# Will this change to a Trainium2 kernel pass its check?

The kernel runs 3 model parts in a row (bertb, ebf, cerebras) on the 8 cores of one Trainium2 chip. It is written with Tile and Bass and kept as a source tree under src/, which a build step joins into one file. The check builds it, runs it in the instruction-level simulator with the race detector on, and compares the outputs with a reference. The source before the change passes.

## The change

~~~diff
--- a/src/bertb/load.py
+++ b/src/bertb/load.py
@@ -1,20 +1,22 @@
 from concourse import bass
 from src.bertb.config import D, SEG0, SEGS, WIN
 from src.bertb.plan import B_DOWN, B_O, PE_OUT
-def first_act(k):
-    for i, name in enumerate("kqv"):
-        w = k.ins[f"bertb_w_{name}"][:, :].rearrange("(k p) n -> p k n", p=128)
-        k.nc.scalar.dma_start(out=k.t["wkqv"][:, i], in_=w).then_inc(k.s.first[f"w{name}"], 16)
+def first(k):
+    nc, s = k.nc, k.s
+    tiles = k.ins["bertb_x"][:, :].rearrange("(t p) d -> p t d", p=128)
+    for engine, names in ((nc.sync, ("x0", "wk", "x2", "x4")), (nc.scalar, ("x1", "wq", "x3", "wv"))):
+        for name in names:
+            if name[0] == "x":
+                part = slice(2 * int(name[1]), 2 * int(name[1]) + 2)
+                out, src = k.t["xs"][:, part, :], tiles[:, part, :]
+            else:
+                out, src = k.t["wkqv"][:, "kqv".index(name[1])], k.ins[f"bertb_w_{name[1]}"][:, :].rearrange("(k p) n -> p k n", p=128)
+            engine.dma_start(out=out, in_=src).then_inc(s.first[name], 16)
 def first_pool(k):
     k.nc.gpsimd.wait_ge(k.s.dve, 1)
     for i, name in enumerate("kqv"):
         b = bass.AP(k.ins[f"bertb_b_{name}"], 0, [[192, 1], [1, 192]])
         k.nc.gpsimd.dma_start(out=k.t["rows0"][0:1, 192 * i : 192 * i + 192], in_=b).then_inc(k.s.first["row"], 16)
-def first_sync(k):
-    nc, s = k.nc, k.s
-    tiles = k.ins["bertb_x"][:, :].rearrange("(t p) d -> p t d", p=128)
-    for i in range(5):
-        nc.sync.dma_start(out=k.t["xs"][:, 2 * i : 2 * i + 2, :], in_=tiles[:, 2 * i : 2 * i + 2, :]).then_inc(s.first[f"x{i}"], 16)
 def rows_sync(k):
     nc, s = k.nc, k.s
     nc.sync.wait_ge(s.dve, 1)
--- a/src/schedule.py
+++ b/src/schedule.py
@@ -41,8 +41,7 @@
         store(tc, outs, dram, t, pid)
 def first_loads(k):
     consts.load_id(k.nc, k.s, k.t)
-    load.first_sync(k)
-    load.first_act(k)
+    load.first(k)
 def bertb(k, pid):
     nc, s, t = k.nc, k.s, k.t
     n = consts.emit(nc, s, Counts(), k.arena, t)
~~~

## Review

The diff merges first_sync and first_act of src/bertb/load.py into one function that splits the x and weight loads over the sync and scalar engines. Which lines in src use the semaphores in s.first, and which call first_sync, first_act or first_pool?

~~~text
$ grep -rnE '\.first\b|first_|"first"|first=|load\.first' src
src/ebf/project.py:30:    nc.tensor.wait_ge(s.first["row1"], 48)
src/ebf/load.py:6:        nc.sync.dma_start(out=pad[:, lo:hi], in_=pb[:, src : src + hi - lo]).then_inc(s.first["pbpad"], 16)
src/ebf/load.py:7:    nc.sync.wait_ge(s.first["pbpad"], 48)
src/ebf/load.py:12:        nc.sync.dma_start(out=k.t["rows1"][0:1, col : col + 768], in_=bass.AP(k.ins[name], 0, [[768, 1], [1, 768]])).then_inc(s.first["row1"], 16)
src/schedule.py:34:            first_loads(k)
src/schedule.py:42:def first_loads(k):
src/schedule.py:44:    load.first_sync(k)
src/schedule.py:45:    load.first_act(k)
src/schedule.py:49:    load.first_pool(k)
src/common/stream.py:37:            nc.sync.dma_start(out=p.tensor[p.third[0]], in_=p.third[1]).then_inc(s.first[p.name], 16)
src/common/stream.py:41:        engine.wait_ge(s.first[p.name], 16)
src/common/consts.py:21:    nc.sync.dma_start(out=t["pid"][0:1], in_=bass.AP(nc.partition_id_tensor, 0, [[1, 1], [1, 1]])).then_inc(s.first["pid"], 16)
src/common/consts.py:35:    nc.vector.wait_ge(s.first["pid"], 16)
src/common/sems.py:27:        first={k: new(f"first_{k}") for k in FIRST},
src/common/vec.py:24:                s.first["vec"], 16
src/common/vec.py:27:    nc.tensor.wait_ge(s.first["vec"], 16 * N_DMA)
src/common/vec.py:28:    nc.tensor.wait_ge(s.first["vec2"], 64)
src/cerebras/fold.py:30:    nc.vector.wait_ge(s.first["row2"], 64)
src/cerebras/load.py:11:            k.nc.sync.dma_start(out=row, in_=k.ins[name][bass.ds(first, 128)].unsqueeze(0)).then_inc(k.s.first["vec2"], 16)
src/cerebras/load.py:20:        nc.sync.dma_start(out=t[0:1, B_V + 128 * i : B_V + 128 * i + 128], in_=ins["cerebras_b_v"][bass.ds(first, 128)].unsqueeze(0)).then_inc(k.s.first["row2"], 16)
src/cerebras/load.py:22:        nc.sync.dma_start(out=t[0:1, col : col + COLS], in_=ins[name][:].unsqueeze(0)).then_inc(k.s.first["row2"], 16)
src/cerebras/load.py:39:    k.nc.sync.dma_start(out=k.t["xs2"][:], in_=rows).then_inc(k.s.first["xs2"], 16)
src/cerebras/out.py:10:    nc.tensor.wait_ge(s.first["xs2"], 16)
src/bertb/project.py:23:    nc.vector.wait_ge(s.first["row"], 48)
src/bertb/project.py:27:            nc.vector.wait_ge(s.first["w" + "kqv"[i - 1]], 16)
src/bertb/project.py:35:        nc.tensor.wait_ge(s.first[f"x{i // 2}"], 16)
src/bertb/ffn.py:23:    nc.tensor.wait_ge(s.first["own"], 64)
src/bertb/ffn.py:24:    nc.tensor.wait_ge(s.first["rows0"], 32)
src/bertb/load.py:4:def first_act(k):
src/bertb/load.py:7:        k.nc.scalar.dma_start(out=k.t["wkqv"][:, i], in_=w).then_inc(k.s.first[f"w{name}"], 16)
src/bertb/load.py:8:def first_pool(k):
src/bertb/load.py:12:        k.nc.gpsimd.dma_start(out=k.t["rows0"][0:1, 192 * i : 192 * i + 192], in_=b).then_inc(k.s.first["row"], 16)
src/bertb/load.py:13:def first_sync(k):
src/bertb/load.py:17:        nc.sync.dma_start(out=k.t["xs"][:, 2 * i : 2 * i + 2, :], in_=tiles[:, 2 * i : 2 * i + 2, :]).then_inc(s.first[f"x{i}"], 16)
src/bertb/load.py:22:        nc.sync.dma_start(out=k.t["rows0"][0:1, col : col + D], in_=bass.AP(k.ins[name], 0, [[D, 1], [1, D]])).then_inc(s.first["rows0"], 16)
src/bertb/load.py:24:        nc.sync.dma_start(out=k.t["gm_bm"][:, i, :], in_=bass.AP(k.ins[name], 0, [[0, 120], [1, D]])).then_inc(s.first["bcast"], 16)
src/bertb/load.py:31:            nc.sync.dma_start(out=k.t["gm_bm0"][64 * b : 64 * b + 64, i, :], in_=src).then_inc(s.first["bcast0"], 16)
src/bertb/load.py:35:    nc.sync.dma_start(out=pad[0:260, :], in_=x[last : last + 260, :]).then_inc(s.first["xpad"], 16)
src/bertb/load.py:36:    nc.sync.dma_start(out=pad[260:264, :], in_=x[0:4, :]).then_inc(s.first["xpad"], 16)
src/bertb/load.py:37:    nc.sync.dma_start(out=own[0:64, 0, :], in_=x[bass.ds(pid * 64, 64), :]).then_inc(s.first["own"], 16)
(45 lines in all)
~~~

The grep showed the waits at src/bertb/project.py lines 23, 27 and 35, and the two old callers at src/schedule.py lines 44 and 45. Which engine waits for each of wk, wq, wv and x0 to x4, and do these waits still cover the readers of wkqv and xs when the loads complete in a new order?

~~~text
$ cat -n src/bertb/project.py | sed -n '1,80p'
1	from concourse import bass
2	from src.bertb.config import HALF, HEAD, SEG0, T
3	from src.bertb.plan import B_KQV, PE_ATTEND
4	from src.common.mm import accumulate
5	from src.common.types import ACT, ALU
6	CHUNKS = ((0, 512), (512, 512), (1024, 256))
7	SELECT = 8
8	def frames(k, n):
9	    nc, s, t = k.nc, k.s, k.t
10	    nc.gpsimd.wait_ge(s.pool, n.pool)
11	    for name in ("qa", "ka", "kb", "qb"):
12	        nc.gpsimd.memset(t[name][64:128, :], 0.0).then_inc(s.pool, 1)
13	    nc.gpsimd.wait_ge(s.pool, n.pool + 4)
14	    for head in range(2):
15	        nc.gpsimd.memset(t["vab"][:, :, head, HEAD:], 1.0).then_inc(s.pool, 1)
16	    nc.gpsimd.wait_ge(s.pool, n.pool + 6)
17	    for name in ("ka", "kb"):
18	        nc.gpsimd.memset(t[name][64:65, :], 1.0).then_inc(s.pool, 1)
19	    return n._replace(pool=n.pool + 8)
20	def select(k, n):
21	    nc, s, par = k.nc, k.s, k.t["par"]
22	    rows = k.t["rows0"][0:1, B_KQV : B_KQV + 576].rearrange("p (i c) -> p i c", i=3)
23	    nc.vector.wait_ge(s.first["row"], 48)
24	    nc.vector.wait_ge(s.dve, n.dve)
25	    for i, (w, p) in enumerate([(rows, 1)] + [(k.t["wkqv"][:, i], 128) for i in range(3)]):
26	        if i:
27	            nc.vector.wait_ge(s.first["w" + "kqv"[i - 1]], 16)
28	        nc.vector.tensor_scalar(w[:, :, 0:64], w[:, :, 0:64], par[0:p, 1:2], None, ALU.mult).then_inc(s.dve, 1)
29	        nc.vector.wait_ge(s.dve, n.dve + 2 * i + 1)
30	        nc.vector.scalar_tensor_tensor(w[:, :, 0:64], w[:, :, 128:192], par[0:p, 0:1], w[:, :, 0:64], ALU.mult, ALU.add).then_inc(s.dve, 1)
31	def transposes(k, n, lo, hi):
32	    nc, s, t = k.nc, k.s, k.t
33	    for i in range(lo, hi):
34	        bank = i % 4
35	        nc.tensor.wait_ge(s.first[f"x{i // 2}"], 16)
36	        if i >= 4:
37	            nc.tensor.wait_ge(s.act if i % 2 else s.dve, (n.act if i % 2 else n.dve) + evacs(i - 4))
38	        for c in range(6):
39	            op = nc.tensor.transpose(k.arena.bank16(bank, 128, 128, 128 * c), t["xs"][:, i, 128 * c : 128 * c + 128], t["ident"][:])
40	        op.then_inc(s.pe, 1)
41	        src = k.arena.bank16(bank, 128, 768).rearrange("p (c q) -> p c q", c=6)
42	        dst = t["xT"][:, :, 128 * i : 128 * i + 128]
43	        pe = n.pe + i + 2 * (i // 4) + 1
44	        if i % 2:
45	            nc.scalar.wait_ge(s.pe, pe)
46	            nc.scalar.copy(dst, src).then_inc(s.act, 1)
47	        else:
48	            nc.vector.wait_ge(s.pe, pe)
49	            nc.vector.tensor_copy(dst, src).then_inc(s.dve, 1)
50	def evacs(i):
51	    return i // 2 + 1 + 2 * (i // 4) + (SELECT if i % 2 == 0 and i >= 4 else 0)
52	def chunk(k, n, c):
53	    nc, s, t = k.nc, k.s, k.t
54	    lo, size = CHUNKS[c]
55	    done = min(4 * c + 4, 10)
56	    for j in range(2):
57	        g = 2 * c + j
58	        if c == 0:
59	            nc.tensor.wait_ge(s.dve, n.dve + 2 + 4 + 2 * j)
60	        if j == 0:
61	            nc.tensor.wait_ge(s.act, n.act + done // 2 + g)
62	            nc.tensor.wait_ge(s.dve, n.dve + done // 2 + g + (SELECT if c else 0))
63	        ps = k.arena.bank(4 + g % 4, 128, size)
64	        accumulate(nc, ps, [(t["wkqv"][:, j, i, 0:128], t["xT"][:, i, lo : lo + size]) for i in range(6)], stop=False)
65	        bias = t["rows0"][:, B_KQV + 192 * j : B_KQV + 192 * j + 128]
66	        accumulate(nc, ps, [(bias, t["ones"][:, 0:size])], start=False).then_inc(s.pe, 1)
67	        nc.vector.wait_ge(s.pe, n.pe + done + g + 1)
68	        nc.scalar.wait_ge(s.pe, n.pe + done + g + 1)
69	        a, b = (t["ka"], t["kb"]) if j == 0 else (t["qa"], t["qbn"])
70	        scale = 0.125 if j else 1.0
71	        nc.vector.tensor_scalar(a[0:64, lo : lo + size], ps[0:64], scale, None, ALU.mult).then_inc(s.dve, 1)
72	        nc.scalar.activation(out=b[0:64, lo : lo + size], in_=ps[64:128], func=ACT.Copy, scale=scale).then_inc(s.act, 1)
73	def emit(k, n):
74	    k.nc.tensor.wait_ge(k.s.pool, 4)
75	    for c in range(3):
76	        transposes(k, n, 4 * c, min(4 * c + 4, 10))
77	        if c == 0:
78	            select(k, n._replace(dve=n.dve + 2))
79	        chunk(k, n, c)
80	    return n._replace(pe=n.pe + 16, act=n.act + 11, dve=n.dve + 11 + SELECT)
~~~

The grep showed first_loads at src/schedule.py lines 42 to 45, called at line 34. What is emitted before and after first_loads, and with what tiles and arena?

~~~text
$ cat -n src/schedule.py | sed -n '1,75p'
1	from contextlib import ExitStack
2	from src.bertb import attend, ffn, load, norms, output, project
3	from src.bertb import plan as bertb_plan
4	from src.cerebras import attend as cer_attend
5	from src.cerebras import fold
6	from src.cerebras import load as cer_load
7	from src.cerebras import mlp as cer_mlp
8	from src.cerebras import out as cer_out
9	from src.cerebras import output as cer_output
10	from src.cerebras import plan as cer_plan
11	from src.cerebras import project as cer_project
12	from src.common import arena as A
13	from src.common import consts, exchange, sems, stream, vec
14	from src.common.kernel import Kernel
15	from src.common.types import BF16, Counts
16	from src.ebf import attend as ebf_attend
17	from src.ebf import gate, hand, merge, mlp, norm_in, taps
18	from src.ebf import load as ebf_load
19	from src.ebf import output as ebf_output
20	from src.ebf import plan as ebf_plan
21	from src.ebf import project as ebf_project
22	def run(tc, ins, outs):
23	    nc = tc.nc
24	    with ExitStack() as stack:
25	        arena = A.Arena(nc, stack)
26	        t = consts.tensors(arena) | bertb_plan.tensors(arena) | ebf_plan.tensors(arena) | cer_plan.tensors(arena)
27	        shapes = {"y0": [1280, 768], "y1": [768, 768], "y1_all": [256, 768], "xpad": [264, 768], "pbpad": [12, ebf_plan.PB]}
28	        dram = {name: nc.dram_tensor(f"{name}_rows", shape, BF16) for name, shape in shapes.items()}
29	        k = Kernel(nc, sems.alloc(tc), t, {}, arena, ins, dram)
30	        done = {(k.s.done, 1): [dram["y0"][:]], (k.s.done, 2): [dram["y1"][:]], (k.s.done, 3): [t["y2_all0"][:]]}
31	        rest = done[k.s.done, 4] = [x[:] for name, x in t.items() if name != "y2_all0"] + [arena.psum[:]]
32	        rest += [dram[x][:] for x in ("y1_all", "xpad", "pbpad")]
33	        with tc.tile_critical(name="stack", done=done):
34	            first_loads(k)
35	            pid = nc.sync.partition_id()
36	            k.u.update(stream.place(arena, bertb_plan.units(ins) + ebf_plan.units(ins, dram["pbpad"], pid) + cer_plan.units(ins, pid)))
37	            rest += [u.tensor[:] for u in k.u.values()]
38	            n = bertb(k, pid)
39	            n = ebf(k, n, pid)
40	            cerebras(k, n, pid)
41	        store(tc, outs, dram, t, pid)
42	def first_loads(k):
43	    consts.load_id(k.nc, k.s, k.t)
44	    load.first_sync(k)
45	    load.first_act(k)
46	def bertb(k, pid):
47	    nc, s, t = k.nc, k.s, k.t
48	    n = consts.emit(nc, s, Counts(), k.arena, t)
49	    load.first_pool(k)
50	    early = [u for u in k.u.values() if not u.after]
51	    stream.load(nc, s, early[:6])
52	    load.rows_sync(k)
53	    load.own_sync(k, pid)
54	    stream.load(nc, s, early[6:])
55	    vec.load(nc, s, k.ins, t["vec_rows"])
56	    cer_load.columns(k, pid)
57	    ebf_load.position_bias(k)
58	    n = project.frames(k, n)
59	    n = project.emit(k, n)
60	    n = project.half_of_b(k, n)
61	    n = attend.emit(k, n)
62	    n = ffn.pads(k, n)
63	    n = attend.send_segs(k, n)
64	    n = attend.send_rest(k, n)
65	    padded = n.pool
66	    n = ffn.zero_rows(k, n)
67	    load.late_sync(k)
68	    ebf_load.rows(k, n.pool)
69	    ffn.residual(k)
70	    n = vec.transpose(nc, s, n, k.arena, t["vec_rows"], t["ident"], t["vec"], 4)
71	    n = ffn.project(k, n, padded)
72	    exchange.grant(k, "kv_free", pe=n.pe)
73	    stream.load(nc, s, [u for u in k.u.values() if 0 < u.after <= ebf_plan.PE_ATTEND])
74	    n = norms.norm_a(k, n)
75	    n = taps.gate(k, n)
~~~

The waits are per name: nc.vector for row, wk, wq and wv in select, nc.tensor for each x. Hazards: other xs or wkqv readers that relied on queue order, an earlier tenant of those bytes, a name with shared semaphores, and a wait on wv ahead of the vector copies. From the diff's tile names: which lines of src touch xs or wkqv?

~~~text
$ grep -rnE '"xs"|"wkqv"|wkqv|FIRST|nc\.scalar\.wait_ge\(s\.(pool|dve), 1\)|scalar\.dma_start' src
src/common/sems.py:18:FIRST = ("pid", "wk", "wq", "wv", "x0", "x1", "x2", "x3", "x4", "vec", "row", "rows0", "xpad", "own", "bcast", "bcast0", "pbpad", "row1", "row2", "vec2", "xs2", "ebf_bias0", "ebf_bias1")
src/common/sems.py:27:        first={k: new(f"first_{k}") for k in FIRST},
src/bertb/project.py:25:    for i, (w, p) in enumerate([(rows, 1)] + [(k.t["wkqv"][:, i], 128) for i in range(3)]):
src/bertb/project.py:39:            op = nc.tensor.transpose(k.arena.bank16(bank, 128, 128, 128 * c), t["xs"][:, i, 128 * c : 128 * c + 128], t["ident"][:])
src/bertb/project.py:64:        accumulate(nc, ps, [(t["wkqv"][:, j, i, 0:128], t["xT"][:, i, lo : lo + size]) for i in range(6)], stop=False)
src/bertb/project.py:89:        accumulate(nc, ps, [(t["xT"][:, j, lo + 128 * i : lo + 128 * i + 128], t["wkqv"][:, 2, j, 0:128]) for j in range(6)], stop=False)
src/bertb/plan.py:9:        ("xs", [128, 10, D], BF16, 0),
src/bertb/plan.py:11:        ("wkqv", [128, 3, 6, 192], BF16, 30816),
src/bertb/load.py:7:        k.nc.scalar.dma_start(out=k.t["wkqv"][:, i], in_=w).then_inc(k.s.first[f"w{name}"], 16)
src/bertb/load.py:17:        nc.sync.dma_start(out=k.t["xs"][:, 2 * i : 2 * i + 2, :], in_=tiles[:, 2 * i : 2 * i + 2, :]).then_inc(s.first[f"x{i}"], 16)
~~~

Each semaphore name is separate in FIRST (src/common/sems.py line 18, allocated at line 27); xs is read at project.py line 39, and wkqv is used at lines 25, 64 and 89. src/bertb/plan.py places xs at 0 and wkqv at 30816. Which other tiles lie on these bytes, and what semaphore counts free them?

~~~text
$ cat -n src/bertb/plan.py | sed -n '1,75p'
1	from concourse import bass
2	from src.bertb.config import D, HALF, LOC, T, WIDE
3	from src.common import arena as A
4	from src.common.stream import Unit, by_chunks
5	from src.common.types import BF16, F32
6	PAD = T + 8
7	def tensors(arena):
8	    first = [
9	        ("xs", [128, 10, D], BF16, 0),
10	        ("xT", [128, 6, PAD], BF16, 15360),
11	        ("wkqv", [128, 3, 6, 192], BF16, 30816),
12	        ("ka", [128, T], BF16, 42336),
13	        ("kb", [128, T], BF16, 44896),
14	        ("qa", [128, T], BF16, 47456),
15	        ("qbn", [64, PAD], BF16, 50016),
16	        ("qb", [128, 8 * HALF], BF16, 52608),
17	        ("vab", [128, 10, 2, 128], BF16, 54080),
18	        ("recv", [128, 8, WIDE], BF16, 59200),
19	        ("rows0", [128, 2112], BF16, 62272),
20	        ("own", [120, 2, D], BF16, 67136),
21	        ("gm_bm", [120, 2, D], BF16, 70208),
22	        ("pm", [128, 12], F32, 73280),
23	        ("nm", [128, 16], BF16, 73344),
24	        ("y0a", [128, 384], BF16, 73568),
25	        ("y0b", [120, D], BF16, 75104),
26	    ]
27	    over_xs = [
28	        ("pt", [128, 4, 512], BF16, 0),
29	        ("mixa", [64, PAD], BF16, 4096),
30	        ("send", [128, 8, LOC], BF16, 6688),
31	        ("rinv", [64, 512], F32, 9632),
32	        ("kept", [64, 2, 480], F32, 11680),
33	    ]
34	    ffn = [
35	        ("zhat0", [128, 384], BF16, 15392),
36	        ("zhat1", [120, D], BF16, 16896),
37	        ("x1T", [128, 6, WIDE], BF16, 18432),
38	        ("hidT", [128, 24, WIDE], BF16, 20736),
39	        ("tmp0", [128, 384], F32, 15392),
40	        ("gm_bm0", [128, 2, 384], BF16, 33024),
41	        ("tmp1", [120, D], F32, 29952),
42	    ]
43	    return A.table(arena, A.WORK, A.END, first + over_xs + ffn)
44	PE_PROJECT, PE_ATTEND, PE_VEC, PE_OUT, PE_NORM, PE_UP, PE_DOWN, PE_END = 1, 17, 20, 23, 25, 29, 53, 58
45	ATT = {"sc": 48, "mx": 48, "nm": 16, "rw": 16, "rc": 5, "st": 50, "ex": 50, "av": 50, "mv": 5}
46	B_KQV, B_O, B_DOWN = 0, 576, 1344
47	def units(ins):
48	    wo, up, down = ins["bertb_w_o"], ins["bertb_w_up"], ins["bertb_w_down"]
49	    lo, hi = slice(0, 64), slice(64, 128)
50	    out = []
51	    for h in range(2):
52	        a = bass.AP(wo, 128 * h * D, [[D, 64], [192 * D, 4], [1, D]])
53	        b = bass.AP(wo, 64 * D, [[D, 64], [192 * D, 4], [1, D]])
54	        out.append(Unit(f"bertb_wo{h}", [128, 4, D], [(lo, a), (hi, b)], PE_NORM))
55	    for b in range(4):
56	        src = up[:, 768 * b : 768 * b + 768].rearrange("(k p) n -> p k n", p=128)
57	        out.append(Unit(f"bertb_up{b}", [128, 6, 768], by_chunks(src, 3), PE_UP + 6 * b + 6))
58	    for b in range(4):
59	        src = down[768 * b : 768 * b + 768, :].rearrange("(k p) n -> p k n", p=128)
60	        out.append(Unit(f"bertb_down{b}", [128, 6, D], by_chunks(src, 3), PE_DOWN + b + 2))
61	    return out
~~~

The plan shows pt, mixa, send, rinv and kept on the bytes of xs, and zhat, x1T and others from 15392 on. The v weights are read at src/bertb/project.py line 89; the waits ahead of that read decide the wv hazard. Which function holds line 89, and what does it wait for before it reads wkqv index 2 and xT?

~~~text
$ cat -n src/bertb/project.py | sed -n '80,130p'
80	    return n._replace(pe=n.pe + 16, act=n.act + 11, dve=n.dve + 11 + SELECT)
81	def values(k, n, c):
82	    nc, s, t = k.nc, k.s, k.t
83	    lo, size = CHUNKS[c]
84	    tiles = size // 128
85	    if c == 2:
86	        nc.tensor.wait_ge(s.act, n.act + 1)
87	    for i in range(tiles):
88	        ps = k.arena.bank(4 + c % 2, 128, 128, 128 * i)
89	        accumulate(nc, ps, [(t["xT"][:, j, lo + 128 * i : lo + 128 * i + 128], t["wkqv"][:, 2, j, 0:128]) for j in range(6)], stop=False)
90	        op = accumulate(nc, ps, [(t["ones"][:, 0:128], t["rows0"][:, B_KQV + 384 : B_KQV + 512])], start=False)
91	    op.then_inc(s.pe, 1)
92	    nc.scalar.wait_ge(s.pe, n.pe + c + 1)
93	    v = k.arena.bank(4 + c % 2, 128, size).rearrange("p (i h c) -> p i h c", i=tiles, h=2)
94	    nc.scalar.copy(t["vab"][:, 4 * c : 4 * c + tiles, :, 0:HEAD], v).then_inc(s.act, 1)
95	def half_of_b(k, n):
96	    nc, s, par = k.nc, k.s, k.t["par"]
97	    nc.gpsimd.wait_ge(s.pool, n.pool)
98	    nc.gpsimd.memset(k.t["qbn"][:, T:], 0.0).then_inc(s.pool, 1)
99	    nc.gpsimd.wait_ge(s.act, n.act)
100	    nc.gpsimd.wait_ge(s.pe, PE_ATTEND)
101	    nc.gpsimd.wait_ge(s.pool, n.pool + 1)
102	    tokens = k.t["qbn"][:, 0:SEG0].rearrange("p (r q) -> p r q", r=8)
103	    halves = k.t["qb"][0:64, :], k.t["send"][0:64].rearrange("p r q -> p (r q)")[:, 0 : 8 * HALF]
104	    for half, out in enumerate(halves):
105	        keep = par[0:64, 1 - half : 2 - half]
106	        first = out[:, 0:256].rearrange("p (r q) -> p r q", r=8)
107	        nc.gpsimd.tensor_scalar(first, tokens[:, :, 32 * half : 32 * half + 32], keep, None, ALU.mult).then_inc(s.pool, 1)
108	        segs = out[:, 256:].rearrange("p (w q) -> p w q", w=24)
109	        nc.gpsimd.tensor_scalar(segs, windows(k.t["qbn"], SEG0 - 4 + 20 * half, 20), keep, None, ALU.mult).then_inc(s.pool, 1)
110	    nc.gpsimd.wait_ge(s.pool, n.pool + 5)
111	    nc.gpsimd.tensor_tensor(halves[0], halves[0], halves[1], ALU.add).then_inc(s.pool, 1)
112	    return n._replace(pool=n.pool + 6)
113	def windows(tensor, first, width):
114	    rows, cols = tensor.shape
115	    return bass.AP(tensor, first, [[cols, rows], [32, 24], [1, width]])
~~~

The values function itself has no wait on wv, but chunk waits on dve counts that include SELECT at line 62. A new hazard is the joining: load.first shares its name with locals such as first at project.py line 106 and with s.first. How does src/build.py join and rename top-level functions?

~~~text
$ grep -rnE . src/build.py
1:"""Joins the modules under src/ into the graded kernel file: python src/build.py [output file].
3:The modules import each other as usual, by full path: "from src.common.arena import place", "from src.common import arena".
4:The walk starts at src/main.py. In the joined file each module's top-level names get the module's path as a prefix, so two
5:modules may use the same name. Not supported: "import *", imports of src modules inside a function, look-ups of a
6:module's names by string (globals(), getattr on a module), assignments to another module's names.
7:"""
8:import ast
9:import json
10:import sys
11:from pathlib import Path
13:SRC = Path(__file__).resolve().parent
14:NAME = (SRC / "NAME").read_text().strip()
15:FUNCS = (ast.FunctionDef, ast.AsyncFunctionDef, ast.Lambda)
16:COMPS = (ast.ListComp, ast.SetComp, ast.DictComp, ast.GeneratorExp)
19:def path_of(module):
20:    return SRC.parent / (module.replace(".", "/") + ".py")
23:def bound(nodes):
24:    """Names that these statements bind in their own scope."""
25:    out, todo = set(), list(nodes)
26:    while todo:
27:        n = todo.pop()
28:        if isinstance(n, (ast.FunctionDef, ast.AsyncFunctionDef, ast.ClassDef)):
29:            out.add(n.name)
30:        elif isinstance(n, (ast.Import, ast.ImportFrom)):
31:            out |= {(a.asname or a.name).split(".")[0] for a in n.names}
32:        elif isinstance(n, COMPS):
33:            todo += [x for x in ast.walk(n) if isinstance(x, ast.NamedExpr)]
34:        elif not isinstance(n, ast.Lambda):
35:            if isinstance(n, ast.Name) and not isinstance(n.ctx, ast.Load):
36:                out.add(n.id)
37:            if isinstance(n, (ast.ExceptHandler, ast.MatchAs, ast.MatchStar)) and n.name:
38:                out.add(n.name)
39:            todo += ast.iter_child_nodes(n)
40:    return out
43:class Module:
44:    def __init__(self, name):
45:        self.name, self.text = name, path_of(name).read_text()
46:        self.tree = ast.parse(self.text, str(path_of(name)))
47:        self.prefix = "" if name == "src.main" else name.removeprefix("src.").replace(".", "_") + "__"
48:        self.names, self.modules, self.drop, self.edits, self.strong, self.futures = {}, {}, [], [], set(), []
(182 lines in all)
~~~

The text of src/build.py lines 4 to 7 says each module's top-level names get the module's path as a prefix; the renaming code itself was not shown. From load_id and consts.emit in schedule.py: do these functions write bytes of xs or wkqv, or stall nc.sync or nc.scalar?

~~~text
$ cat -n src/common/consts.py | sed -n '1,70p'
1	from concourse import bass
2	from src.common import arena as A
3	from src.common.types import ALU, BF16, F32, U32
4	def tensors(arena):
5	    return A.table(
6	        arena, A.CONST, A.DIAG,
7	        [
8	            ("ident", [128, 128], BF16, 0),
9	            ("flip", [128, 128], BF16, 256),
10	            ("ones", [128, 512], BF16, 512),
11	            ("vec", [128, 384], F32, 1536),
12	            ("vec_rows", [128, 3, 128], BF16, 3072),
13	            ("par", [128, 8], F32, 3840),
14	            ("pid", [128, 1], U32, 3872),
15	            ("id_row", [128, 2], BF16, 3904),
16	            ("bit", [128, 1], U32, 3936),
17	            ("stat", [128, 32], F32, 3968),
18	        ],
19	    )
20	def load_id(nc, s, t):
21	    nc.sync.dma_start(out=t["pid"][0:1], in_=bass.AP(nc.partition_id_tensor, 0, [[1, 1], [1, 1]])).then_inc(s.first["pid"], 16)
22	def emit(nc, s, n, arena, t):
23	    nc.vector.memset(t["rows0"][:], 0.0).then_inc(s.dve, 1)
24	    nc.vector.memset(t["vec_rows"][:], 0.0).then_inc(s.dve, 1)
25	    nc.vector.memset(t["ones"][:], 1.0).then_inc(s.dve, 1)
26	    nc.vector.memset(t["par"][:, 4:5], -0.5).then_inc(s.dve, 1)
27	    nc.gpsimd.memset(t["ident"][:], 0.0).then_inc(s.pool, 1)
28	    nc.gpsimd.memset(t["flip"][:], 0.0).then_inc(s.pool, 1)
29	    nc.gpsimd.wait_ge(s.pool, n.pool + 2)
30	    for name, base, step, width in (("ident", 0, -1, 128), ("flip", -119, 1, 128)):
31	        nc.gpsimd.affine_select(
32	            out=t[name][:], in_=t[name][:], compare_op=ALU.not_equal, fill=1.0, base=base, pattern=[[step, width]], channel_multiplier=1
33	        ).then_inc(s.pool, 1)
34	    par, row, bit = t["par"], t["id_row"], t["bit"]
35	    nc.vector.wait_ge(s.first["pid"], 16)
36	    nc.vector.tensor_copy(row[0:1, 0:1], t["pid"][0:1]).then_inc(s.dve, 1)
37	    nc.vector.tensor_scalar(bit[0:1], t["pid"][0:1], 1, None, ALU.bitwise_and).then_inc(s.dve, 1)
38	    nc.vector.wait_ge(s.dve, n.dve + 6)
39	    nc.vector.tensor_copy(row[0:1, 1:2], bit[0:1]).then_inc(s.dve, 1)
40	    nc.tensor.wait_ge(s.dve, n.dve + 7)
41	    index = arena.bank(7, 128, 2)
42	    nc.tensor.matmul(index, t["ones"][0:1, 0:128], row[0:1, :], start=True, stop=True).then_inc(s.pe, 1)
43	    nc.vector.wait_ge(s.pe, n.pe + 1)
44	    nc.vector.tensor_copy(par[:, 0:1], index[:, 1:2]).then_inc(s.dve, 1)
45	    nc.vector.tensor_scalar(par[:, 1:2], index[:, 1:2], -1.0, 1.0, ALU.mult, ALU.add).then_inc(s.dve, 1)
46	    nc.vector.tensor_scalar(par[:, 2:3], index[:, 0:1], 0.5, None, ALU.is_gt).then_inc(s.dve, 1)
47	    nc.vector.tensor_scalar(par[:, 3:4], index[:, 0:1], 6.5, None, ALU.is_lt).then_inc(s.dve, 1)
48	    return n._replace(pe=n.pe + 1, pool=n.pool + 4, dve=n.dve + 11)
~~~

load_id and consts.emit write tiles listed in consts.tensors, plus rows0 at line 23 and the bank arena.bank(7) at lines 41-42, and nothing there stalls nc.sync or nc.scalar; arena bases are not seen. From the plan's over_xs list: which lines write pt, mixa, send, rinv or kept, the later tenants of the bytes of xs, and what wait stands beside them?

~~~text
$ grep -rnE '"(pt|mixa|send|rinv|kept)"|PE_ATTEND|PE_PROJECT' src
src/ebf/plan.py:13:PE_ATTEND = PE_SCALE + 1
src/ebf/plan.py:14:PE_PROJECT = PE_ATTEND + 7
src/ebf/plan.py:15:PE_MERGE = PE_PROJECT + 8
src/ebf/plan.py:78:        out.append(Unit(f"ebf_bias{b}", [LOC, 6, D], parts[0:2], PE_ATTEND + 2 + 4 * b, parts[2]))
src/ebf/plan.py:80:        out.append(Unit(f"ebf_out{b}", [128, 6, D], by_chunks(rows("out", D * b, D * b + D), 3), PE_PROJECT))
src/schedule.py:73:    stream.load(nc, s, [u for u in k.u.values() if 0 < u.after <= ebf_plan.PE_ATTEND])
src/schedule.py:101:    stream.load(k.nc, k.s, [u for u in k.u.values() if u.after > ebf_plan.PE_ATTEND])
src/cerebras/plan.py:7:PE_PROJECT = before.PE_END
src/cerebras/plan.py:8:PE_ATTEND = PE_PROJECT + 6
src/cerebras/plan.py:9:PE_OUT = PE_ATTEND + 9
src/cerebras/plan.py:56:        out.append(Unit(f"cerebras_{name}", [128, 12, 256], parts, PE_PROJECT + 2 * i + 2))
src/bertb/project.py:3:from src.bertb.plan import B_KQV, PE_ATTEND
src/bertb/project.py:100:    nc.gpsimd.wait_ge(s.pe, PE_ATTEND)
src/bertb/project.py:103:    halves = k.t["qb"][0:64, :], k.t["send"][0:64].rearrange("p r q -> p (r q)")[:, 0 : 8 * HALF]
src/bertb/plan.py:28:        ("pt", [128, 4, 512], BF16, 0),
src/bertb/plan.py:29:        ("mixa", [64, PAD], BF16, 4096),
src/bertb/plan.py:30:        ("send", [128, 8, LOC], BF16, 6688),
src/bertb/plan.py:31:        ("rinv", [64, 512], F32, 9632),
src/bertb/plan.py:32:        ("kept", [64, 2, 480], F32, 11680),
src/bertb/plan.py:44:PE_PROJECT, PE_ATTEND, PE_VEC, PE_OUT, PE_NORM, PE_UP, PE_DOWN, PE_END = 1, 17, 20, 23, 25, 29, 53, 58
src/bertb/attend.py:62:    nc.scalar.activation(out=k.t["pt"][:, e % RING, 0:nq], in_=k.arena.bank(3 + e % 3, 128, nq), func=ACT.Exp).then_inc(att["ex"], 1)
src/bertb/attend.py:67:    values, exps = k.t["vab"][:, i, "ab".index(head), :], k.t["pt"][:, e % RING, 0:nq]
src/bertb/attend.py:77:    nc.scalar.activation(out=t["rinv"][:, 0:nq], in_=k.arena.bank(mix_bank(c), 64, nq, row0=64), func=ACT.Ln).then_inc(s.act, 1)
src/bertb/attend.py:79:    rinv = k.t["rinv"][:, 0 : CHUNKS[c][2]]
src/bertb/attend.py:85:    num, rinv = k.arena.bank(mix_bank(c), 64, nq), t["rinv"][:, 0:nq]
src/bertb/attend.py:90:        nc.vector.tensor_tensor(t["mixa"][:, q0 : q0 + nq], num, rinv, ALU.mult).then_inc(att["mv"], 1)
src/bertb/attend.py:94:        nc.vector.tensor_scalar(t["kept"][:, half, 0:nq], rinv, t["par"][0:64, 1 - half : 2 - half], None, ALU.mult).then_inc(s.dve, 1)
src/bertb/attend.py:97:        out = t["send"][64:128]
src/bertb/attend.py:103:        op = nc.vector.tensor_tensor(out, by(num), by(t["kept"][:, half, 0:nq]), ALU.mult)
src/bertb/attend.py:128:        nc.vector.memset(k.t["mixa"][:, edge], 0.0)
src/bertb/attend.py:165:    segs = windows(t["mixa"], SEG0 - 4, 40).rearrange("p (g r) q -> p g r q", g=3)
src/bertb/attend.py:166:    nc.gpsimd.tensor_copy(t["send"][0:64, :, 64:].rearrange("p r (g q) -> p g r q", g=3), segs).then_inc(s.pool, 1)
src/bertb/attend.py:174:    nc.gpsimd.tensor_copy(t["send"][0:64, :, 0:64], t["mixa"][:, 0:SEG0].rearrange("p (r q) -> p r q", r=8)).then_inc(s.pool, 1)
src/bertb/attend.py:181:    exchange.scatter(k, k.t["recv"][rows, :, cols], k.t["send"][rows, :, cols], sem, "R p S f -> S p R f")
~~~

pt is written by nc.scalar at attend.py line 62 and mixa by nc.vector at lines 90 and 128; both engines waited for pe counts at project.py lines 67 and 68 earlier, if attend follows. From the stream.load calls in schedule.py: on which engine do these loads queue, and where does stream.place put their bytes?

~~~text
$ cat -n src/common/stream.py | sed -n '1,60p'
1	from typing import NamedTuple
2	from src.common.arena import BASE, N_SLOT, SLOT
3	from src.common.sems import N_LOAD
4	from src.common.types import BF16
5	class Unit(NamedTuple):
6	    name: str
7	    shape: list
8	    halves: list
9	    done: int
10	    third: tuple = ()
11	def by_chunks(source, k):
12	    rows = slice(None)
13	    return [((rows, slice(0, k)), source[:, 0:k]), ((rows, slice(k, None)), source[:, k:])]
14	class Placed(NamedTuple):
15	    name: str
16	    tensor: object
17	    number: int
18	    halves: list
19	    after: int
20	    third: tuple
21	def place(arena, units):
22	    out = {}
23	    for u, unit in enumerate(units):
24	        assert len(unit.halves) == 2, unit.name
25	        t = arena.place(unit.name, unit.shape, BF16, BASE + u % N_SLOT * SLOT)
26	        out[unit.name] = Placed(unit.name, t, u, unit.halves, units[u - N_SLOT].done if u >= N_SLOT else 0, unit.third)
27	    return out
28	def load(nc, s, units):
29	    for p in units:
30	        if p.after:
31	            nc.sync.wait_ge(s.pe, p.after)
32	        if p.number >= N_LOAD:
33	            nc.sync.wait_ge(s.load[p.number % N_LOAD], 32 * (p.number // N_LOAD))
34	        for index, source in p.halves:
35	            nc.sync.dma_start(out=p.tensor[index], in_=source).then_inc(s.load[p.number % N_LOAD], 16)
36	        if p.third:
37	            nc.sync.dma_start(out=p.tensor[p.third[0]], in_=p.third[1]).then_inc(s.first[p.name], 16)
38	def arrived(engine, s, p):
39	    engine.wait_ge(s.load[p.number % N_LOAD], 32 * (p.number // N_LOAD + 1))
40	    if p.third:
41	        engine.wait_ge(s.first[p.name], 16)
~~~

stream.load queues on nc.sync (lines 35 and 37) and place puts slots at BASE plus a multiple of SLOT (line 25); both values come from src/common/arena.py by the import at line 2. Do the slots, the constants, or the bases WORK and END put other live bytes on xs or wkqv?

~~~text
$ grep -rnE 'BASE|SLOT|WORK|END|CONST|DIAG|def |assert' src/common/arena.py
2:BASE = 16512
3:SLOT = 9216
4:N_SLOT = 11
5:CONST = BASE + N_SLOT * SLOT
6:CONST_BYTES = 4096
7:DIAG = CONST + CONST_BYTES
8:DIAG_BYTES = 30720
9:WORK = DIAG + DIAG_BYTES
10:END = 229344
13:    def __init__(self, nc, stack):
15:        stack.enter_context(nc.sbuf_tensor("slab", [128, END - BASE], U8))
18:    def place(self, name, shape, dtype, offset):
19:        assert BASE <= offset and offset % 32 == 0, (name, offset)
21:    def bank(self, b, rows, cols, lo=0, row0=0):
23:    def bank16(self, b, rows, cols, lo=0):
25:def table(arena, base, limit, rows):
31:        assert base + offset + size <= limit, (name, base + offset + size, limit)
~~~

The arena puts CONST, DIAG and WORK after the eleven slots, so stream slots end before xs and wkqv. What is left is the start of attend, whose mixa memset at src/bertb/attend.py line 128 writes bytes of xs. Which engine order and which wait precede it, and where is values called?

~~~text
$ cat -n src/bertb/attend.py | sed -n '104,160p'
104	    op.then_inc(att["mv"], 1)
105	PIECES = [(c, u, piece) for c in range(len(CHUNKS)) for u in range(len(units(c))) for piece in range(3)]
106	EARLY = 12
107	def step(j):
108	    return (j - EARLY) * 25 // 30 if j < 42 else 26 + (j - 42) * 3 // 2
109	def ahead(c, i):
110	    out = [(score, *PIECES[j]) for j in range(EARLY, len(PIECES)) if step(j) == N_KEY * c + i]
111	    if i in (5, 6) and c + 1 < len(CHUNKS):
112	        u = len(units(c + 1))
113	        out += [(turn, c + 1, j) for j in range(u) if (j == u - 1) == (i == 6)]
114	    return out
115	def run(k, item):
116	    item[0](k, *item[1:])
117	    if item[0] is score and item[3] == 2:
118	        negate(k, *item[1:3])
119	def emit(k, n):
120	    nc, s = k.nc, k.s
121	    nc.tensor.wait_ge(s.act, n.act)
122	    nc.tensor.wait_ge(s.dve, n.dve)
123	    nc.tensor.wait_ge(s.pool, 12)
124	    tables.load(k, tables.LOG_EXP)
125	    nc.scalar.wait_ge(s.pe, n.pe)
126	    nc.vector.wait_ge(s.pe, n.pe)
127	    for edge in (slice(SEG0 - 4, SEG0), slice(T, T + 8)):
128	        nc.vector.memset(k.t["mixa"][:, edge], 0.0)
129	    for c in range(3):
130	        for piece in PIECES[4 * c : 4 * c + 4]:
131	            run(k, (score, *piece))
132	        project.values(k, n, c)
133	    turn(k, 0, 0)
134	    turn(k, 0, 1)
135	    row_copy(k, 0)
136	    nc.tensor.wait_ge(s.act, n.act + 3)
137	    n = n._replace(pe=n.pe + 3, act=n.act + 3)
138	    for e in range(3):
139	        turned(k, e)
140	    for c in range(len(CHUNKS)):
141	        for i in range(N_KEY):
142	            exponential(k, c, i)
143	            if i == 1 and c:
144	                log_sum(k, n, c - 1)
145	            if i == 3 and c:
146	                inverse(k, n, c - 1)
147	                mix(k, n, c - 1)
148	            for item in ahead(c, i):
149	                if item == (score, 2, 0, 0):
150	                    nc.tensor.wait_ge(s.pool, n.pool)
151	                run(k, item)
152	            if i == 6 and c + 1 < len(CHUNKS):
153	                row_copy(k, c + 1)
154	            product(k, c, i)
155	            if N_KEY * c + i + 3 < N_KEY * len(CHUNKS):
156	                turned(k, N_KEY * c + i + 3)
157	    log_sum(k, n, c)
158	    inverse(k, n, c)
159	    mix(k, n, c)
160	    return n._replace(act=n.act + 2 * len(CHUNKS), dve=n.dve + 4)
~~~

Before the mixa memset, attend.emit lines 125 and 126 make nc.scalar and nc.vector wait for n.pe, which is 17 after project.emit; values is called at line 132, after nc.tensor waits for n.dve at line 122.

## Verdict

1. The change moves x1, x3 to nc.scalar and wk to nc.sync. Slices, sources and semaphore names stay the same.
2. Counts: each of the eight names has its own semaphore (sems.py 18, 27) and one increment of 16 from one load. nc.tensor waits for each x (project.py 35) and nc.vector for each weight (27), so no queue order is relied on.
3. Weights: chunk 0 reads wk after dve n.dve+6 (2 copies, 2 row operations, 2 for wk) and wq after n.dve+8 (line 59). attend.emit line 122 waits for n.dve, which includes SELECT, before values reads wv at line 89.
4. Blocking: nc.vector stands at wv before chunk 0's copies, but none of the eight loads has a wait ahead of it in load.first or load_id. A late wv costs time only.
5. Memory: pt, mixa, send, rinv and kept reuse xs. attend.py 125-126 and project.py 100 wait for pe 17, after the transposes. Stream slots and constants lie below WORK (arena.py 2-9).
6. Joining: build.py lines 4-7 prefix top-level names by module, and bound works by scope; the renaming code was not read, so a clash on first is open but unlikely.
7. The risk that weighs most is the late wv; it comes out as delay. The kernel likely passes.

Forecast: passes.

## The check

~~~text
tile_stack_bertb_ebf_cerebras.py: 44 modules, 2097 lines
Relative error of output 0 in the simulator: 3.541e-03
Relative error of output 1 in the simulator: 5.658e-03
Relative error of output 2 in the simulator: 6.468e-03
1 passed
~~~

## What the pass rests on

The check passed, so the wait on wv and the joining both came out without a failure. The reads of xs rest on the tensor engine's wait on each x at src/bertb/project.py line 35. In lib, which lines raise RaceCondition or report uninitialized reads, so that the failure without this wait can be named?

~~~text
$ grep -rnE 'RaceCondition|uninitialized|potentially conflicting|SemaphoreRace' lib/concourse
(library or docs, not printed)
~~~

The grep pointed to lib/concourse/race_detector.pyi lines 41 to 54 and 141 for the race exceptions, and to bass_interp_rust.pyi line 453 for the option check_uninitialized_reads. In race_detector.pyi, when does the race detector raise RaceCondition on a DMA?

~~~text
$ cat -n lib/concourse/race_detector.pyi | sed -n '56,135p'
(library or docs, not printed)
~~~

Those lines did not show when the detector raises on a DMA. This run asks whether the tensor engine's wait on the x semaphores, at project.py line 35, is what keeps the split loads safe, and whether the race detector is what reports its absence.

The wait at src/bertb/project.py line 35 holds nc.tensor until the load of tiles 2j and 2j+1 of xs, where j is i // 2, has counted 16 on its own semaphore. That order holds whichever queue carries the load, so moving x1 and x3 to nc.scalar is harmless. Without it, the transposes at line 39 can read xs while the DMA that writes it is still in flight, since nothing else that was read makes nc.tensor wait for these loads.

~~~diff
--- a/src/bertb/project.py
+++ b/src/bertb/project.py
@@ -32,7 +32,6 @@
     nc, s, t = k.nc, k.s, k.t
     for i in range(lo, hi):
         bank = i % 4
-        nc.tensor.wait_ge(s.first[f"x{i // 2}"], 16)
         if i >= 4:
             nc.tensor.wait_ge(s.act if i % 2 else s.dve, (n.act if i % 2 else n.dve) + evacs(i - 4))
         for c in range(6):
~~~

The check should fail with a data race: the race detector likely raises RaceCondition on a transpose by the tensor engine that reads xs, against the DMA write of x0 that no wait orders before it.

~~~text
tile_stack_bertb_ebf_cerebras.py: 44 modules, 2096 lines
E   concourse.bass_interp.WorkerRaceCondition: Worker process crashed during simulation: 1 (exit code 1), 2 (exit code 1), 3 (exit code 1), 4 (exit code 1), 5 (exit code 1), 6 (exit code 1), 7 (exit code 1), 8 (exit code 1)
E   Worker 1 raised bass_rust.RaceCondition: Single-core race (core 0)
E   READ(timed_kernel/xs_104) without proper synchronization with prior op WRITE(timed_kernel/xs_104) that updates first_x0 to 16, but this READ only waited on first_x0 >= 0. The prior op is SDMA packets on HWDGE queue of SP (qSPDynamicHW) engines 0,1,2,3,4,5,6,7,8,9,10,11,12,13,14,15 (#1 on engine 0).
E   Prior Instruction I-199 :  SP DMACopy out=[dt.bfloat16@timed_kernel/xs_104_set:[[7680, 128], [768, 2], [1, 768]]] in=[dt.bfloat16@bertb_x_set:[[768, 128], [98304, 2], [1, 768]]] queue=qSPDynamicHW mode=Copy oob_is_err=True cce_op=AluOpType.bypass single_packet=False ant_dge_precooked=True  update:S[first_x0]+=16 layer=timed_kernel
E   Current Instruction I-356 :  PE Matmult wait:S[pool]>=4 out=[dt.bfloat16@psum_set:[[8192, 128], [1, 128]]] in=[dt.bfloat16@timed_kernel/ident_94_set:[[128, 128], [1, 128]], dt.bfloat16@timed_kernel/xs_104_set:[[7680, 128], [1, 128]]] start_tensor_calc=True stop_tensor_calc=True is_transpose=True tile_size=(128, 128) tile_position=(0, 0)  layer=timed_kernel
E   Prior WRITE AP: PhysicalAccessPattern(ap=[[7680, 128], [768, 2], [1, 768]], offset=0, dtype=dt.bfloat16, dynamic_ap_info=None, memref='timed_kernel/xs_104', memsetref='timed_kernel/xs_104_set', shape_register=None, bass_ap=None)
E   Current READ AP: PhysicalAccessPattern(ap=[[7680, 128], [1, 128]], offset=0, dtype=dt.bfloat16, dynamic_ap_info=None, memref='timed_kernel/xs_104', memsetref='timed_kernel/xs_104_set', shape_register=None, bass_ap=None)
E   Shadow view of prior WRITE:10
E   Shadow view of current READ:31
E   Prior Instruction Traceback:
E     File "test_sim_stack_bertb_ebf_cerebras.py", line 1161, in test_tile_stack_bertb_ebf_cerebras
E       _rtest()
E     File "test_sim_stack_bertb_ebf_cerebras.py", line 867, in test_tile_stack_bertb_ebf_cerebras
E       _ret = tile_stack_bertb_ebf_cerebras_kernel(tc, ins, outs)
E     File "src/main.py:15, in tile_stack_bertb_ebf_cerebras_kernel
E       schedule__run(tc, ins, outs)
E     File "src/schedule.py:34, in schedule__run
E       schedule__first_loads(k)
E     File "src/schedule.py:44, in schedule__first_loads
E       bertb_load__first(k)
E     File "src/bertb/load.py:14, in bertb_load__first
E       engine.dma_start(out=out, in_=src).then_inc(s.first[name], 16)
E   Current Instruction Traceback:
E     File "test_sim_stack_bertb_ebf_cerebras.py", line 1161, in test_tile_stack_bertb_ebf_cerebras
E       _rtest()
E     File "test_sim_stack_bertb_ebf_cerebras.py", line 867, in test_tile_stack_bertb_ebf_cerebras
E       _ret = tile_stack_bertb_ebf_cerebras_kernel(tc, ins, outs)
E     File "src/main.py:15, in tile_stack_bertb_ebf_cerebras_kernel
E       schedule__run(tc, ins, outs)
E     File "src/schedule.py:38, in schedule__run
E       n = schedule__bertb(k, pid)
E     File "src/schedule.py:58, in schedule__bertb
E       n = bertb_project__emit(k, n)
E     File "src/bertb/project.py:75, in bertb_project__emit
E       bertb_project__transposes(k, n, 4 * c, min(4 * c + 4, 10))
E     File "src/bertb/project.py:38, in bertb_project__transposes
E       op = nc.tensor.transpose(k.arena.bank16(bank, 128, 128, 128 * c), t["xs"][:, i, 128 * c : 128 * c + 128], t["ident"][:])
E   caused by RuntimeError: in instruction I-356: OpDebugInfo(OpDebugInfoData { op_name: None, tensorizer_id: None, filename: Some("tile_stack_bertb_ebf_cerebras.py"), lineno: Some(271), bass_funcname: Some("bertb_project__transposes"), kernel_name: Some("test_tile_stack_bertb_ebf_cerebras:timed_kernel"), 
E   (The other workers' errors are in this exception's `raised`, and on stderr.)
1 failed
~~~

## Why

In src/bertb/load.py the change moves the x1 and x3 loads of tile xs to nc.scalar and the wk load of tile wkqv to nc.sync, but each load still increments its own semaphore by 16. In src/bertb/project.py, nc.tensor waits for each x at line 35 and nc.vector for each weight at line 27. The changed kernel passed. With line 35 deleted, worker 1 raised RaceCondition: a PE transpose read xs while the x0 write on the SP queue was unordered. That load was on nc.sync before the change too, so the run does not isolate the moved loads x1, x3 and wk, or the weight waits.

Both queue assignments passed with a wait on each x load's own semaphore before its transposes, and deleting those waits from the changed kernel left the x0 read unordered.

Read before the verdict: src/bertb/project.py:1-80, src/schedule.py:1-75, src/bertb/plan.py:1-75, src/bertb/project.py:80-130, src/common/consts.py:1-70, src/common/stream.py:1-60, src/bertb/attend.py:104-160.
